# Will this change to a Trainium2 kernel pass its check?

The kernel runs 3 model parts in a row (tinyllama, hgrn, minicpm2) on the 8 cores of one Trainium2 chip. It is written with Tile and Bass and kept as a source tree under src/, which a build step joins into one file. The check builds it, runs it in the instruction-level simulator with the race detector on, and compares the outputs with a reference. The source before the change passes.

## The change

~~~diff
--- a/src/hgrn/mlp.py
+++ b/src/hgrn/mlp.py
@@ -4,19 +4,22 @@
 from src.hgrn.config import D, KT, OWNERS
 def row(cx, whole):
     return norm.gathered_row(cx, cx["sums_allxg2" + whole.name][:OWNERS], whole.groups, D, "row4", (7,), whole.name)
-def up(cx, part, whole, ring, early=False):
+def up(cx, part, whole, ring, early=0):
     x = cx["xg2_all" + whole.name]
     tokens = within(part, whole)
     hid = cx.tile("hid2", [128, 4, part.n], BF16, part.name)
     ktiles = [(k, x[:, k // 2, (k % 2) * whole.n + tokens.start : (k % 2) * whole.n + tokens.stop]) for k in range(KT)]
+    waiting = []
     for i in range(4):
         ps = cx.bank([128, 2, part.n], F32, ring)
         for side, at in enumerate((i * 128, 512 + i * 128)):
             last = matmul.accumulate(cx, [(ps[:, side], lambda k, at=at: cx.stream.ktile("wgu2", k, "wgu2_rest")[:, at : at + 128])], ktiles)
-        if early and i == 0:
-            yield last
-        glu.gated_pair(cx, ps[:], cx["row4" + whole.name][:, tokens], hid[:, i, :])
-        yield
+        waiting.append((i, ps))
+        if i >= early:
+            for j, ps in waiting:
+                glu.gated_pair(cx, ps[:], cx["row4" + whole.name][:, tokens], hid[:, j, :])
+            waiting = []
+        yield last
 def down(cx, part, ring):
     nc, hid, n = cx.nc, cx["hid2" + part.name], part.n
     out = cx.tile("part2", [128, 8, 2, n], BF16, part.name)
--- a/src/minicpm2/mix.py
+++ b/src/minicpm2/mix.py
@@ -4,12 +4,12 @@
 from src.minicpm2.plan import past
 def run(cx):
     nc, p, new_v = cx.nc, cx["p3"], cx["new_v"]
-    ps = cx.bank([128, BLOCKS, ROWS], BF16, (4,))
+    ps = cx.bank([128, BLOCKS, ROWS], BF16, (0,))
     for k in range(BLOCKS):
         transpose.to_bank(cx, ps[:, k, :], [(0, p[:, k * 128 : k * 128 + 128])])
     spread = cx.tile("spread3", [ROWS, SEQS], BF16)
     nc.vector.tensor_tensor(out=spread[:], in0=cx["own3"][:], in1=p[:, 640:641].to_broadcast([ROWS, SEQS]), op=ALU.mult)
-    new = cx.bank([SEQS, ROWS], BF16, (5,))
+    new = cx.bank([SEQS, ROWS], BF16, (1,))
     transpose.to_bank(cx, new, [(0, spread[:])])
     pT, p_new = cx.tile("pT3", [128, BLOCKS, ROWS], BF16), cx["p_new"]
     nc.vector.tensor_copy(pT[:], ps[:])
--- a/src/minicpm2/mlp.py
+++ b/src/minicpm2/mlp.py
@@ -8,8 +8,8 @@
     gate, lift = (cx.bank([SEQS, HIDDEN], F32, (n,)) for n in (4, 5))
     for k in range(KT):
         for ps, at in ((gate, 0), (lift, HIDDEN)):
-            nc.tensor.matmul(ps[:], lhsT=h[:, k // 2, k % 2, :], rhs=cx.stream.ktile("wgu3", k)[:, at : at + HIDDEN], start=k == 0, stop=k == KT - 1)
-        yield
+            last = nc.tensor.matmul(ps[:], lhsT=h[:, k // 2, k % 2, :], rhs=cx.stream.ktile("wgu3", k)[:, at : at + HIDDEN], start=k == 0, stop=k == KT - 1)
+        yield last
     side, hid = cx.tile("side3", [SEQS, HIDDEN], BF16), cx.tile("hid3", [SEQS, HIDDEN], BF16)
     nc.scalar.activation(out=side[:], in_=gate[:], func=ACT.Silu, scale=scale[:])
     nc.vector.scalar_tensor_tensor(out=hid[:], in0=lift[:], scalar=scale[:], in1=side[:], op0=ALU.mult, op1=ALU.mult)
--- a/src/schedule.py
+++ b/src/schedule.py
@@ -88,7 +88,7 @@
     cx.spare = (2, 3)
     some(turning, 6)
     go(projected)
-    summed, up, scale = finish1.reduce(cx, B, 6), mlp2.up(cx, A, A, (0, 1, 4, 5), early=True), mlp2.row(cx, A)
+    summed, up, scale = finish1.reduce(cx, B, 6), mlp2.up(cx, A, A, (0, 1, 4, 5), early=1), mlp2.row(cx, A)
     some(summed, 1)
     some(scale, 1)
     some(up, 1)
@@ -104,7 +104,6 @@
     some(up, 2)
     projected, down = project2.run(cx, TAIL, B, 6), mlp2.down(cx, A, ANY)
     some(projected, 2)
-    some(up, 1)
     go(projected, sent, up, finish1.store(cx, A, 5))
     tail = mlp2.few(cx, TAIL, TAIL, mlp2.row(cx, TAIL), (0, 1))
     cx.stream.hold(some(tail, 1))
@@ -114,23 +113,24 @@
     some(projected, 1)
     return projected, down
 def minicpm2(cx, projected, down):
-    body = (unit for stage in (mlp2.up(cx, BODY, BODY, (4, 5, 6), early=True), mlp2.down(cx, BODY, (4, 5, 6))) for unit in stage)
+    body = (unit for stage in (mlp2.up(cx, BODY, BODY, (4, 5, 6), early=2), mlp2.down(cx, BODY, (4, 5, 6))) for unit in stage)
     scale, asking, scored = mlp2.row(cx, BODY), qkv3.run(cx), scores.run(cx)
     go(projected)
     cx.stream.hold(some(asking, 1))
-    cx.stream.feed("wgu3", "wd3")
+    cx.stream.feed("wgu3")
     go(down, finish1.store(cx, B, 2), asking)
     some(scored, 1)
     some(scale, 1)
-    some(body, 1)
-    go(scale)
-    some(body, 1)
-    go(scored, mix.run(cx))
-    some(body, 5)
+    some(body, 2)
+    go(scale, scored, mix.run(cx))
+    some(body, 2)
     go(project3.run(cx))
     go(body, finish2.reduce(cx, A, A, 1), finish2.store(cx, A, 2))
     matmul.keep_warm(cx, 1024, 3)
-    go(mlp3.up(cx), mlp3.down(cx))
+    raised = mlp3.up(cx)
+    cx.stream.hold(some(raised, 1))
+    cx.stream.feed("wd3")
+    go(raised, mlp3.down(cx))
     last = finish3.run(cx)
     some(last, 1)
     go(finish2.reduce(cx, BODY, BODY, 3), finish2.store(cx, B, 2), last)
~~~

## Review

The diff changes the order of units in src/schedule.py, the PSUM banks in mix.py, and what the up generators yield. This look, taken from the hunks of src/schedule.py, asks where some, go, hold and feed come from, and what stands ahead of the changed lines.

~~~text
$ cat -n src/schedule.py | sed -n '1,80p'
1	from concourse import bass, mybir
2	from src.common import arena, consts, matmul, vectors
3	from src.common.chunks import A, B, BODY, TAIL
4	from src.common.ctx import BF16, F32, Ctx
5	from src.common.exchange import Exchange
6	from src.common.stream import Stream
7	from src.common.weave import run as go, some
8	from src.tinyllama import plan as p1, inputs, qkv as qkv1, attention, project as project1, mlp as mlp1, finish as finish1
9	from src.hgrn import plan as p2, gates, scan, project as project2, mlp as mlp2, finish as finish2
10	from src.minicpm2 import plan as p3, cache, qkv as qkv3, scores, mix, project as project3, mlp as mlp3, finish as finish3
11	LOADS = p1.LOADS + p2.LOADS + p3.LOADS
12	BUFFERS = consts.BUFFERS + p1.BUFFERS + p2.BUFFERS + p3.BUFFERS + [b for load in LOADS for b in load.buffers()]
13	EXCHANGES = p1.EXCHANGES | p2.EXCHANGES | p3.EXCHANGES
14	GROUPS = (
15	    ("mixA", "mixB", "xg1A", "xg1B", "xg1 sums A", "xg1 sums B"),
16	    ("part1A", "y0gA", "y0g sums A"),
17	    ("zA", "part1B", "xg2A", "xg2 sums A", "y0gB", "y0g sums B"),
18	    ("zT", "xg2T", "xg2 sums T", "zD", "y0A", "part2T", "x3", "xg2D", "xg2 sums D", "part2A", "y0B"),
19	    ("m", "x4", "part2D", "y1A", "y2", "y1B"),
20	)
21	ORDERED = {getattr(mybir.EngineType, e) for e in ("PE", "Activation", "DVE", "Pool", "SP")}
22	ANY = tuple(range(7))
23	def run(tc, ins, outs):
24	    places = arena.solve(BUFFERS)
25	    with tc.tile_pool(name="arena", bufs=1) as sbuf, tc.psum_pool(name="banks", bufs=1) as psum:
26	        cx = Ctx(tc, dict(ins), outs, sbuf, psum, places)
27	        owned = bass.ds((cx.pid % 6) * 256, 256)
28	        for name in ("hgrn_w_o", "minicpm2_w_o"):
29	            cx.ins[name + "_own"] = cx.ins[name][:, owned]
30	        cx.stream = Stream(cx, LOADS)
31	        with tc.manual_schedule(engines=ORDERED):
32	            start(cx)
33	            minicpm2(cx, *hgrn(cx, tinyllama(cx)))
34	            cx.exchange.finish()
35	def start(cx):
36	    consts.warm(cx)
37	    consts.identity(cx, "ident", BF16)
38	    consts.identity(cx, "ident32", F32)
39	    inputs.load_angles(cx)
40	    inputs.load(cx)
41	    cx.stream.feed("wo1")
42	    cx.stream.feed("wgu1", count=10)
43	    inputs.load_own(cx)
44	    vectors.load(cx)
45	    cx.stream.feed("wgu1")
46	    cx.exchange = Exchange(cx, [[(name, EXCHANGES[name]) for name in group] for group in GROUPS])
47	def tinyllama(cx):
48	    qkv1.run(cx)
49	    consts.build(cx)
50	    attention.run(cx, {1: lambda: attention.send(cx, A), 2: lambda: attention.send(cx, B)})
51	    vectors.turn(cx)
52	    gates.prepare(cx)
53	    p1.join_ends(cx)
54	    first, second = project1.run(cx, A, 0), project1.run(cx, B, 1)
55	    some(first, 1)
56	    some(second, 1)
57	    go(first, second)
58	    up, scale = mlp1.up_by_rows(cx, A), mlp1.row(cx, A)
59	    cx.stream.hold(some(up, 1))
60	    cx.stream.feed("wd1", "wg2", "wp2", "wgu2", "k_past")
61	    some(up, 6)
62	    some(scale, 1)
63	    some(up, 3)
64	    go(scale)
65	    some(up, 4)
66	    scale, down = mlp1.row(cx, B), mlp1.down(cx, A, ANY)
67	    some(scale, 1)
68	    go(up)
69	    up = mlp1.up(cx, B, early=True)
70	    some(up, 1)
71	    go(scale)
72	    some(up, 2)
73	    go(down)
74	    return up
75	def hgrn(cx, up):
76	    summed = finish1.reduce(cx, A, 6)
77	    some(up, 2)
78	    some(summed, 1)
79	    some(up, 1)
80	    go(summed)
~~~

The lines show that places come from arena.solve(BUFFERS), and that some and go come from src/common/weave.py; they do not show how hold and feed act. From the rest of the changed file, this look asks what order of units stands in hgrn and minicpm2.

~~~text
$ cat -n src/schedule.py | sed -n '80,145p'
80	    go(summed)
81	    go(up)
82	    cx.stream.feed("wgu2_rest")
83	    p2.join_ends(cx)
84	    go(gates.run(cx, A, (0, 1, 2, 3, 4)), scan.run(cx, A, [A]))
85	    down, projected = mlp1.down(cx, B, ANY), project2.run(cx, A, A, 6)
86	    go(down)
87	    turning = cache.turn(cx, lambda: cx.spare)
88	    cx.spare = (2, 3)
89	    some(turning, 6)
90	    go(projected)
91	    summed, up, scale = finish1.reduce(cx, B, 6), mlp2.up(cx, A, A, (0, 1, 4, 5), early=True), mlp2.row(cx, A)
92	    some(summed, 1)
93	    some(scale, 1)
94	    some(up, 1)
95	    go(summed, scale)
96	    some(up, 1)
97	    gated = gates.run(cx, B, (0, 1, 2, 3, 4))
98	    cx.stream.hold(some(gated, 1))
99	    cx.stream.feed("wd2", "wq3")
100	    go(gated)
101	    sent = scan.run(cx, B, [TAIL, BODY])
102	    some(sent, 1)
103	    qkv3.prepare(cx)
104	    some(up, 2)
105	    projected, down = project2.run(cx, TAIL, B, 6), mlp2.down(cx, A, ANY)
106	    some(projected, 2)
107	    some(up, 1)
108	    go(projected, sent, up, finish1.store(cx, A, 5))
109	    tail = mlp2.few(cx, TAIL, TAIL, mlp2.row(cx, TAIL), (0, 1))
110	    cx.stream.hold(some(tail, 1))
111	    cx.stream.feed("v_past", "wp3")
112	    go(tail, turning, finish2.reduce(cx, TAIL, TAIL, 6))
113	    projected = project2.run(cx, BODY, B, 5)
114	    some(projected, 1)
115	    return projected, down
116	def minicpm2(cx, projected, down):
117	    body = (unit for stage in (mlp2.up(cx, BODY, BODY, (4, 5, 6), early=True), mlp2.down(cx, BODY, (4, 5, 6))) for unit in stage)
118	    scale, asking, scored = mlp2.row(cx, BODY), qkv3.run(cx), scores.run(cx)
119	    go(projected)
120	    cx.stream.hold(some(asking, 1))
121	    cx.stream.feed("wgu3", "wd3")
122	    go(down, finish1.store(cx, B, 2), asking)
123	    some(scored, 1)
124	    some(scale, 1)
125	    some(body, 1)
126	    go(scale)
127	    some(body, 1)
128	    go(scored, mix.run(cx))
129	    some(body, 5)
130	    go(project3.run(cx))
131	    go(body, finish2.reduce(cx, A, A, 1), finish2.store(cx, A, 2))
132	    matmul.keep_warm(cx, 1024, 3)
133	    go(mlp3.up(cx), mlp3.down(cx))
134	    last = finish3.run(cx)
135	    some(last, 1)
136	    go(finish2.reduce(cx, BODY, BODY, 3), finish2.store(cx, B, 2), last)
~~~

How hold and feed act is open; cx.stream is built from src/common/stream.py at line 30 of src/schedule.py. This look asks how hold, feed and ktile work.

~~~text
$ cat -n src/common/stream.py | sed -n '1,80p'
1	from concourse import mybir
2	from src.common.ctx import BF16
3	RING = 4
4	class Load:
5	    def __init__(self, name, first, last, pieces):
6	        self.name, self.first, self.last, self.pieces = name, first, last, pieces
7	    def buffers(self):
8	        out = []
9	        for i, (shape, *_) in enumerate(self.pieces):
10	            size = 2
11	            for n in shape[1:]:
12	                size *= n
13	            out.append((f"{self.name}.{i}", size, self.first, self.last))
14	        return out
15	class Stream:
16	    def __init__(self, cx, loads):
17	        self.cx, self.turn, self.gate = cx, 0, None
18	        self.loads = {load.name: load for load in loads}
19	        self.arrived = {load.name: [] for load in loads}
20	        self.ring = [cx.tc.alloc_semaphore(f"weights{i}") for i in range(RING)]
21	    def feed(self, *names, count=None):
22	        for name in names:
23	            todo = self.loads[name].pieces[len(self.arrived[name]) :]
24	            for shape, fill, *prepare in todo[:count]:
25	                self._start(name, shape, fill, *prepare)
26	    def hold(self, instruction):
27	        self.gate = instruction
28	    def _start(self, name, shape, fill, prepare=None):
29	        cx, semaphore = self.cx, self.ring[self.turn % RING]
30	        self.turn += 1
31	        tile = cx.tile(f"{name}.{len(self.arrived[name])}", shape, BF16)
32	        parts = fill(cx.ins, tile)
33	        if prepare is not None:
34	            prepare(cx.nc, tile)
35	        with cx.tc.tile_critical(name="load", done={(semaphore, 16 * len(parts)): [tile]}):
36	            section = cx.tc.active_crit_inst
37	            for dst, src in parts:
38	                cx.nc.sync.dma_start(out=dst, in_=src).then_inc(semaphore, 16)
39	        if self.gate is not None:
40	            how = mybir.DependencyInfo(mybir.DependencyClass.Sync, mybir.DependencyReason.DATA)
41	            cx.tc.add_manual_dep(section, self.gate.ins.name, how, reason="weights held for an exchange")
42	            self.gate = None
43	        self.arrived[name].append(tile)
44	    def ktile(self, name, k, *more):
45	        for tile in [tile for load in (name, *more) for tile in self.arrived[load]]:
46	            if k < tile.shape[1]:
47	                return tile[:, k, :]
48	            k -= tile.shape[1]
49	        raise IndexError((name, k))
50	def by_ktiles(count, columns, chunk, parts):
51	    def piece(k, n):
52	        def fill(ins, t):
53	            out = []
54	            for at, src in parts(ins):
55	                src = src.rearrange("(kt p) n -> p kt n", p=128)[:, k : k + n]
56	                out.append((t[:, :, at : at + src.shape[2]], src))
57	            return out
58	        return [128, n, columns], fill
59	    return [piece(k, min(chunk, count - k)) for k in range(0, count, chunk)]
~~~

Stream answers hold and feed: hold keeps one instruction, lines 39-42 tie it to the next piece alone, and pieces rotate over 4 semaphores. The src/schedule.py lines show mix.run beside scores. This look, from the ctx.py import in both, asks how bank and tile share memory.

~~~text
$ cat -n src/common/ctx.py | sed -n '1,60p'
1	from concourse import mybir
2	BF16, F32, I32 = mybir.dt.bfloat16, mybir.dt.float32, mybir.dt.int32
3	ALU, ACT = mybir.AluOpType, mybir.ActivationFunctionType
4	BANK = 2048
5	class Ctx:
6	    def __init__(self, tc, ins, outs, sbuf, psum, places):
7	        self.tc, self.nc, self.ins, self.outs = tc, tc.nc, ins, outs
8	        self.sbuf, self.psum, self.places = sbuf, psum, places
9	        self.live, self.turns = {}, {}
10	        self.pid = self.nc.sync.partition_id()
11	    def tile(self, name, shape, dtype, chunk=""):
12	        place = name + chunk if name + chunk in self.places else name
13	        offset, step, slots = self.places[place]
14	        turn = self.turns.get(place, 0)
15	        self.turns[place] = turn + 1
16	        size = 2 if dtype == BF16 else 4
17	        for n in shape[1:]:
18	            size *= n
19	        assert size <= step, f"{name}: {size} bytes in a buffer of {step}"
20	        t = self.sbuf.tile(list(shape), dtype, offset=offset + (turn % slots) * step, name=f"{name}{turn}")
21	        self.live[name + chunk] = t
22	        return t
23	    def __getitem__(self, name):
24	        return self.live[name]
25	    def bank(self, shape, dtype, ring):
26	        turn = self.turns.get(ring, 0)
27	        self.turns[ring] = turn + 1
28	        return self.psum.tile(list(shape), dtype, offset=ring[turn % len(ring)] * BANK, name=f"bank{ring[turn % len(ring)]}")
~~~

Bank ownership is the question that the mix.py hunk raises first. This look, from the cx.bank calls of the diff, asks which banks each stage under src takes, and which others use banks 0 and 1, or 4, 5 and 6 in minicpm2.

~~~text
$ grep -rnE 'cx\.bank\(|cx\.spare|def to_bank|def few' src
src/minicpm2/mix.py:7:    ps = cx.bank([128, BLOCKS, ROWS], BF16, (4,))
src/minicpm2/mix.py:12:    new = cx.bank([SEQS, ROWS], BF16, (5,))
src/minicpm2/mix.py:18:    out = cx.bank([128, 6, 64], F32, (6,))
src/minicpm2/mix.py:32:    ps = cx.bank([64, 6, 128], BF16, (0,))
src/minicpm2/mlp.py:8:    gate, lift = (cx.bank([SEQS, HIDDEN], F32, (n,)) for n in (4, 5))
src/minicpm2/mlp.py:16:    ps = cx.bank([120, 4, SEQS], BF16, (6,))
src/minicpm2/mlp.py:23:    ps = cx.bank([128, 384], F32, (0,))
src/minicpm2/project.py:8:    banks = [cx.bank([128, SEQS], F32, (1 + m,)) for m in range(2)]
src/minicpm2/finish.py:9:    ps = cx.bank([128, 384], F32, (1,))
src/minicpm2/cache.py:9:        ps = cx.bank([128, BLOCKS * 128], BF16, ring())
src/minicpm2/scores.py:6:    ps = cx.bank([ROWS, 1024], F32, (2,))
src/minicpm2/qkv.py:27:    ps = cx.bank([SEQS, 320], F32, (0,))
src/minicpm2/qkv.py:49:    ps = cx.bank([64, 4, SEQS], BF16, (1,))
src/schedule.py:87:    turning = cache.turn(cx, lambda: cx.spare)
src/schedule.py:88:    cx.spare = (2, 3)
src/common/transpose.py:2:def to_bank(cx, ps, blocks, at=0):
src/common/norm.py:24:    ps = cx.bank([128, n * rows], F32, ring)
src/common/norm.py:34:    ps = cx.bank([rows, groups], F32, ring)
src/common/norm.py:44:    ps = cx.bank([rows, groups], F32, ring)
src/common/vectors.py:24:    ps = cx.bank([128, COUNT], BF16, (7,))
src/common/matmul.py:10:    ps = cx.bank([128, 512], F32, (bank,))
src/common/residual.py:7:    ps = cx.bank([128, n], F32, ring)
src/common/residual.py:20:    ps = cx.bank([1, n], F32, (7,))
src/common/residual.py:31:        ps = cx.bank([rows, 256], BF16, ring)
src/tinyllama/inputs.py:31:        ps = cx.bank([128, 384], BF16, (2, 3))
src/tinyllama/inputs.py:43:        ps = cx.bank([128, 4, 128], BF16, (0, 1))
src/tinyllama/mlp.py:21:    banks = [cx.bank([128, 2, n], F32, (i,)) for i in range(6)]
src/tinyllama/mlp.py:37:        ps = cx.bank([128, 2, n], F32, (6, 0, 1, 2, 3, 4, 5))
src/tinyllama/mlp.py:48:        ps = cx.bank([128, 2, n], F32, ring)
src/tinyllama/project.py:6:    ps = cx.bank([128, 2, n], F32, (bank,))
src/tinyllama/attention.py:9:    cx.live["mix_banks"] = [cx.bank([128, 384], F32, (4 + pair,)) for pair in range(HEADS // 2)]
src/tinyllama/attention.py:30:    banks = [cx.bank([128, keys], F32, (0, 1, 6)) for _ in range(2)]
src/tinyllama/attention.py:43:    ps = cx.bank([128, t + 1, 128], BF16, (2, 3))
src/tinyllama/qkv.py:11:    banks = [cx.bank([128, 384], F32, (b,)) for b in BANKS]
src/tinyllama/qkv.py:39:    ps = cx.bank([128, 64], BF16, (7,))
src/tinyllama/qkv.py:45:    swapped = cx.bank([128, m, width], F32, (7,))
src/hgrn/gates.py:14:        ps[name] = cx.bank([128, n], F32, (bank,))
src/hgrn/mlp.py:13:        ps = cx.bank([128, 2, part.n], F32, ring)
src/hgrn/mlp.py:25:        ps = cx.bank([128, 2, n], F32, ring)
src/hgrn/mlp.py:35:def few(cx, part, whole, scale, banks):
(43 lines in all)
~~~

The diff moves the first two banks of mix.py to 0 and 1; mix stays directly behind scores, as in line 128 of src/schedule.py. This look asks who writes and reads those two banks in mix.py, and what the rest of the file allocates.

~~~text
$ cat -n src/minicpm2/mix.py | sed -n '1,50p'
1	from src.common import transpose
2	from src.common.ctx import ALU, BF16, F32
3	from src.minicpm2.config import BLOCKS, ROWS, SEQS
4	from src.minicpm2.plan import past
5	def run(cx):
6	    nc, p, new_v = cx.nc, cx["p3"], cx["new_v"]
7	    ps = cx.bank([128, BLOCKS, ROWS], BF16, (4,))
8	    for k in range(BLOCKS):
9	        transpose.to_bank(cx, ps[:, k, :], [(0, p[:, k * 128 : k * 128 + 128])])
10	    spread = cx.tile("spread3", [ROWS, SEQS], BF16)
11	    nc.vector.tensor_tensor(out=spread[:], in0=cx["own3"][:], in1=p[:, 640:641].to_broadcast([ROWS, SEQS]), op=ALU.mult)
12	    new = cx.bank([SEQS, ROWS], BF16, (5,))
13	    transpose.to_bank(cx, new, [(0, spread[:])])
14	    pT, p_new = cx.tile("pT3", [128, BLOCKS, ROWS], BF16), cx["p_new"]
15	    nc.vector.tensor_copy(pT[:], ps[:])
16	    nc.scalar.copy(p_new[:SEQS], new[:])
17	    yield
18	    out = cx.bank([128, 6, 64], F32, (6,))
19	    nc.vector.memset(out[:], 0.0)
20	    for q in range(6):
21	        for k in range(BLOCKS + 1):
22	            for i in range(4):
23	                b = 4 * q + i
24	                weights, values = (pT[:, k], past(cx, "v_past", b, k)) if k < BLOCKS else (p_new, new_v[:])
25	                nc.tensor.matmul(out[32 * i : 32 * i + 3, q, :], lhsT=weights[:, 3 * b : 3 * b + 3], rhs=values, start=k == 0, stop=k == BLOCKS)
26	    yield
27	    _send(cx, out)
28	def _send(cx, out):
29	    nc = cx.nc
30	    m4 = cx.tile("m4", [128, 6, 64], BF16)
31	    nc.vector.tensor_copy(m4[:], out[:])
32	    ps = cx.bank([64, 6, 128], BF16, (0,))
33	    for q in range(6):
34	        transpose.to_bank(cx, ps[:, q, :], [(0, m4[:, q, :])])
35	    mA, mB = cx.tile("mA", [128, SEQS], BF16), cx.tile("mB", [64, SEQS], BF16)
36	    for g, to in enumerate((mA[0:64], mA[64:128], mB[:])):
37	        src = ps[:].rearrange("p q (i r) -> p q i r", r=32)[:, :, :, g]
38	        nc.vector.tensor_copy(to.rearrange("p (q i) -> p q i", i=4), src)
39	    cx.exchange.send_192("m", cx["m_full"], cx["m_half"], mA[:], mB[:])
~~~

ctx.py lines 25-28 show that a bank is a fixed 2048-byte offset with a turn per ring; mix.py takes 6 for out and 0 again in _send. Lifetimes of SBUF tiles remain open, from cx.places and p2, p3 of src/schedule.py. This look asks which lifetimes the hgrn plan gives.

~~~text
$ grep -rnE . src/hgrn/plan.py
1:from src.common.chunks import A, B, BODY, TAIL
2:from src.common.ctx import BF16, F32
3:from src.common.stream import Load, by_ktiles
4:from src.hgrn.config import KT
5:BUFFERS = [
6:    ("half_bias", 8, "in", "gatesB"), ("bias_o", 512, "in", "proj2B"), ("ones_row", 384, "in", "proj2B"),
7:    ("row3", 768, "gatesA", "gatesB", 2), ("gate_pre", 768, "gatesA", "gatesB", 2), ("gate_tanh", 768, "gatesA", "gatesB", 2),
8:    ("keep", 768, "gatesA", "gatesB", 4), ("leave", 768, "gatesA", "gatesB", 2), ("feed", 768, "gatesA", "gatesB", 4),
9:    ("lift2", 768, "gatesA", "gatesB", 2), ("side2", 384, "gatesA", "gatesB", 4), ("trail", 768, "gatesA", "gatesB", 4),
10:    ("z", 384, "gatesA", "mix", 4), ("z_full", 3072, "upB", "tail"), ("z_half", 3456, "upB", "tail"), ("z_fullT", 384, "gatesB", "tail"), ("z_halfT", 448, "gatesB", "tail"),
11:    ("xn2", 1536, "downB", "proj3", 3), ("xg2", 768, "downB", "mix", 3), ("xg2_allA", 6144, "upB", "proj3"), ("xg2_allT", 768, "gatesB", "proj3"), ("xg2_allD", 5376, "gatesB", "proj3"),
12:    ("row4", 768, "mid", "proj3", 3), ("hid2", 1536, "mid", "proj3", 3),
13:    ("part2A", 6144, "up2", "up3"), ("part2T", 768, "up2", "up3"), ("part2D", 5376, "up2", "up3"), ("recv2A", 6144, "gatesB", "proj3"), ("recv2T", 768, "gatesB", "proj3"), ("recv2D", 5376, "tail", "up3"),
14:    ("y1", 1536, "up2", "fin3"), ("x3", 100, "up2", "up3"), ("x3_all", 832, "gatesB", "qkv3"),
15:]
16:def rows_192(name):
17:    def fill(ins, t):
18:        src = ins[name]
19:        whole = src.rearrange("(c r) n -> r c n", r=192)
20:        pairs = src.rearrange("(j h r) n -> h r j n", h=2, r=192)
21:        return [(t[:, 0:8], whole[0:128]), (t[0:64, 8:12], pairs[0, 128:192]), (t[64:128, 8:12], pairs[1, 128:192])]
22:    return [([128, KT, 256], fill)]
23:_gate_up = by_ktiles(KT, 1024, 1, lambda ins: [(0, ins["hgrn_w_mgate"]), (512, ins["hgrn_w_mup"])])
24:LOADS = [
25:    Load("wg2", "upA", "gatesB", by_ktiles(KT, 640, 2, lambda ins: [(0, ins["hgrn_w_f"]), (256, ins["hgrn_w_u"]), (448, ins["hgrn_w_y"])])),
26:    Load("wp2", "upA", "proj2B", rows_192("hgrn_w_o_own")),
27:    Load("wgu2", "upA", "proj3", _gate_up[:3]),
28:    Load("wgu2_rest", "gatesA", "proj3", _gate_up[3:]),
29:    Load("wd2", "gatesB", "proj3", by_ktiles(4, 1536, 1, lambda ins: [(0, ins["hgrn_w_mdown"])])),
30:]
31:def join_ends(cx):
32:    for t in cx.stream.arrived["wg2"]:
33:        cx.nc.scalar.copy(t[:, :, 192:256], t[:, :, 384:448])
34:def _part(c):
35:    return {
36:        "z": [("z_full", c.name, [128, 8, c.n], BF16), ("z_half", c.name, [128, 9, c.n], BF16)],
37:        "xg2": [("xg2_all", c.name, [128, 8, 2 * c.n], BF16)],
38:        "xg2 sums ": [("sums_all", "xg2" + c.name, [8, c.n], F32)],
39:        "part2": [("recv2", c.name, [128, 8, 2 * c.n], BF16)],
40:    }
(43 lines in all)
~~~

The wd3 feed of the diff moves past project3 and body. This look, from the p3 import in src/schedule.py, asks which lifetimes the minicpm2 plan gives to wgu3, wd3 and the tiles of mix.py.

~~~text
$ grep -rnE . src/minicpm2/plan.py
1:from src.common.ctx import BF16
2:from src.common.stream import Load, by_ktiles
3:from src.hgrn.plan import rows_192
4:from src.minicpm2.config import BLOCKS, KT, PAIRS, SEQS
5:BUFFERS = [
6:    ("kT3", PAIRS * 642 * 2, "mid", "scores"),
7:    ("h3", KT * 24 * 2, "qkv3", "qkv3"), ("flat3", 1280, "qkv3", "qkv3"), ("angles3", 128, "up2", "qkv3"),
8:    ("rot3", 1024, "qkv3", "qkv3", 3), ("turned3", 512, "qkv3", "qkv3"), ("new_v", 128, "up2", "mix"),
9:    ("qz", 1880, "up2", "scores"), ("own3", 48, "up2", "mix"), ("spread3", 48, "mix", "mix"),
10:    ("p3", 1284, "scores", "mix"), ("pT3", 720, "mix", "mix"), ("p_new", 144, "up2", "mix"),
11:    ("m4", 768, "mix", "mix"), ("mA", 48, "mix", "fin3"), ("mB", 48, "mix", "fin3"),
12:    ("m_full", 384, "tail", "proj3"), ("m_half", 448, "tail", "proj3"),
13:    ("xn3", 192, "proj3", "proj3"), ("sq3", 96, "proj3", "proj3"), ("x4", 100, "up2", "fin3"), ("x4_all", 832, "tail", "fin3"),
14:    ("h4", KT * 24 * 2, "up3", "up3"), ("side3", 960, "up3", "up3"), ("hid3", 960, "up3", "up3"), ("hidT3", 192, "up3", "up3"),
15:    ("part3", 768, "up3", "fin3"), ("y2", 768, "fin3", "fin3"), ("recv3", 6144, "tail", "fin3"),
16:]
17:STEP = 3
18:def _past(name):
19:    def piece(b):
20:        def fill(ins, t):
21:            return [(t[:], ins[name].rearrange("b h (p k) e -> p (b h) (k e)", k=BLOCKS)[:, b : b + STEP])]
22:        return [128, STEP, BLOCKS * 64], fill
23:    return [piece(b) for b in range(0, SEQS, STEP)]
24:def past(cx, name, b, k):
25:    return cx.stream.arrived[name][b // STEP][:, b % STEP, k * 64 : k * 64 + 64]
26:def _down(ins, t):
27:    return [(t[:], ins["minicpm2_w_down"].rearrange("(k p) n -> p k n", p=120))]
28:LOADS = [
29:    Load("k_past", "upA", "proj2B", _past("minicpm2_k_past")),
30:    Load("wq3", "gatesB", "qkv3", by_ktiles(KT, 320, 4, lambda ins: [(at, ins["minicpm2_w_" + x]) for at, x in ((0, "q"), (192, "k"), (256, "v"))])),
31:    Load("v_past", "tail", "mix", _past("minicpm2_v_past")),
32:    Load("wp3", "tail", "proj3", rows_192("minicpm2_w_o_own")),
33:    Load("wgu3", "qkv3", "up3", by_ktiles(KT, 960, 1, lambda ins: [(0, ins["minicpm2_w_gate"]), (480, ins["minicpm2_w_up"])])),
34:    Load("wd3", "qkv3", "up3", [([120, 4, 1536], _down)]),
35:]
36:EXCHANGES = {
37:    "m": [("m_full", "", [128, 8, SEQS], BF16), ("m_half", "", [128, 9, SEQS], BF16)],
38:    "x4": [("x4_all", "", [128, 8, 50], BF16)],
39:    "y2": [("recv3", "", [128, 8, 384], BF16)],
40:}
~~~

The units of down in hgrn/mlp.py now follow project3.run in the order of src/schedule.py. This look asks in which unit down sends part2, and what it allocates and reads.

~~~text
$ cat -n src/hgrn/mlp.py | sed -n '1,60p'
1	from src.common import glu, matmul, norm
2	from src.common.chunks import within
3	from src.common.ctx import ACT, ALU, BF16, F32
4	from src.hgrn.config import D, KT, OWNERS
5	def row(cx, whole):
6	    return norm.gathered_row(cx, cx["sums_allxg2" + whole.name][:OWNERS], whole.groups, D, "row4", (7,), whole.name)
7	def up(cx, part, whole, ring, early=False):
8	    x = cx["xg2_all" + whole.name]
9	    tokens = within(part, whole)
10	    hid = cx.tile("hid2", [128, 4, part.n], BF16, part.name)
11	    ktiles = [(k, x[:, k // 2, (k % 2) * whole.n + tokens.start : (k % 2) * whole.n + tokens.stop]) for k in range(KT)]
12	    for i in range(4):
13	        ps = cx.bank([128, 2, part.n], F32, ring)
14	        for side, at in enumerate((i * 128, 512 + i * 128)):
15	            last = matmul.accumulate(cx, [(ps[:, side], lambda k, at=at: cx.stream.ktile("wgu2", k, "wgu2_rest")[:, at : at + 128])], ktiles)
16	        if early and i == 0:
17	            yield last
18	        glu.gated_pair(cx, ps[:], cx["row4" + whole.name][:, tokens], hid[:, i, :])
19	        yield
20	def down(cx, part, ring):
21	    nc, hid, n = cx.nc, cx["hid2" + part.name], part.n
22	    out = cx.tile("part2", [128, 8, 2, n], BF16, part.name)
23	    nc.gpsimd.memset(out[:, OWNERS:], 0.0)
24	    for s in range(OWNERS):
25	        ps = cx.bank([128, 2, n], F32, ring)
26	        for m in range(2):
27	            at = s * 256 + m * 128
28	            matmul.accumulate(cx, [(ps[:, m], lambda k, at=at: cx.stream.ktile("wd2", k)[:, at : at + 128])], [(k, hid[:, k, :]) for k in range(4)])
29	        (nc.scalar.copy if s % 2 else nc.vector.tensor_copy)(out[:, s], ps[:])
30	        yield
31	    _send(cx, part, out)
32	def _send(cx, part, out):
33	    recv = cx["recv2" + part.name]
34	    cx.exchange.send("part2" + part.name, [(recv[:], out[:].rearrange("p s m t -> p s (m t)"), "R p S f -> S p R f")], form="rearrange")
35	def few(cx, part, whole, scale, banks):
36	    nc, x, n, tokens = cx.nc, cx["xg2_all" + whole.name], part.n, within(part, whole)
37	    hid = cx.tile("hid2", [128, 4, n], BF16, part.name)
38	    ktiles = [(k, x[:, k // 2, (k % 2) * whole.n + tokens.start : (k % 2) * whole.n + tokens.stop]) for k in range(KT)]
39	    ps = cx.bank([128, 2, 4, n], F32, (banks[0],))
40	    for side in range(2):
41	        for i in range(4):
42	            at = side * 512 + i * 128
43	            last = matmul.accumulate(cx, [(ps[:, side, i], lambda k: cx.stream.ktile("wgu2", k, "wgu2_rest")[:, at : at + 128])], ktiles)
44	    yield last
45	    for _ in scale:
46	        pass
47	    row = cx["row4" + whole.name][:, tokens].unsqueeze(1).to_broadcast([128, 8, n])
48	    pre, side = cx.tile("pre", [128, 2, 4, n], F32), cx.tile("side", [128, 4, n], BF16)
49	    nc.vector.tensor_tensor(out=pre[:].rearrange("p s i t -> p (s i) t"), in0=ps[:].rearrange("p s i t -> p (s i) t"), in1=row, op=ALU.mult)
50	    nc.scalar.activation(out=side[:], in_=pre[:, 0], func=ACT.Silu)
51	    nc.vector.tensor_tensor(out=hid[:], in0=side[:], in1=pre[:, 1], op=ALU.mult)
52	    out = cx.tile("part2", [128, 8, 2, n], BF16, part.name)
53	    nc.gpsimd.memset(out[:, OWNERS:], 0.0)
54	    ps = cx.bank([128, OWNERS, 2, n], F32, (banks[1],))
55	    for s in range(OWNERS):
56	        for m in range(2):
57	            at = s * 256 + m * 128
58	            matmul.accumulate(cx, [(ps[:, s, m], lambda k: cx.stream.ktile("wd2", k)[:, at : at + 128])], [(k, hid[:, k, :]) for k in range(4)])
59	    nc.vector.tensor_copy(out[:, :OWNERS], ps[:])
60	    _send(cx, part, out)
~~~

The exchange groups of src/schedule.py lines 14-20 list m, x4 and part2D in one group. This look, from the Exchange import there, asks which semaphores the sends use and whether their order matters.

~~~text
$ cat -n src/common/exchange.py | sed -n '1,80p'
1	from concourse import mybir
2	from concourse.replica_groups import get_cc_xor_peer_info
3	from src.common.ctx import F32
4	GROUPS = [list(range(8))]
5	ARMS = 256
6	FROM_ALL = "recv3"
7	DRAM = "dram"
8	SLOTS = 64
9	ROWS = "R p f -> S p R f"
10	class Exchange:
11	    def __init__(self, cx, groups):
12	        self.cx, self.groups, self.at, self.todo, self.unread = cx, groups, -1, [], {}
13	        self._open_next()
14	    def _open_next(self):
15	        self.at += 1
16	        if self.at == len(self.groups):
17	            return
18	        cx, group = self.cx, self.groups[self.at]
19	        self.todo = [name for name, _ in group]
20	        self._settle()
21	        landing = [self._landing(*tile) for _, tiles in group for tile in tiles]
22	        slots = SLOTS if self.at == 0 else 2 * len(landing)
23	        self.opening = cx.tc.collective(replica_groups=GROUPS, shared_outs=landing, sems=slots, stream=f"group{self.at % 2}")
24	        self.cc = self.opening.__enter__()
25	        self.free = list(self.cc.sems)
26	    def _landing(self, buffer, chunk, shape, dtype):
27	        cx = self.cx
28	        if buffer != DRAM:
29	            tile = cx.tile(buffer, shape, dtype, chunk)
30	            if buffer == FROM_ALL:
31	                cx.nc.gpsimd.memset(tile[:], 0.0)
32	            return tile[:]
33	        cx.live[DRAM + chunk] = cx.nc.dram_tensor(f"landing_{chunk}", list(shape), dtype)
34	        return cx[DRAM + chunk][:, :, :]
35	    def _sent(self, name):
36	        assert self.todo.pop(0) == name, name
37	        if not self.todo:
38	            self.opening.__exit__(None, None, None)
39	            self._open_next()
40	    def _settle(self, loose=2):
41	        for key in list(self.unread)[: max(len(self.unread) - loose, 0)]:
42	            cc, slot, count, sources = self.unread.pop(key)
43	            cc.wait_inc(slot, count, acquire_for_writing=sources, block_collective=True)
44	    def finish(self):
45	        self._settle(0)
46	    def send(self, name, parts, form="repeat"):
47	        assert self.todo[0] == name, (self.todo, name)
48	        self._settle(3)
49	        cc, arrived, read = self.cc, self.free.pop(), self.free.pop()
50	        total = 0
51	        for dst, src, pattern in parts:
52	            total += cc.remote_dma_broadcast_einops(dst, src, remote_sem=arrived, local_sem=read, **{form: pattern})
53	        cc.wait_inc(arrived, total, acquire=[dst for dst, _, _ in parts])
54	        count = len(parts) * self.cx.nc.gpsimd.remote_dma_broadcast_local_sem_inc
55	        self.unread[name] = (cc, read, count, [src for _, src, _ in parts])
56	        self._sent(name)
57	    def send_192(self, name, full, half, sent_full, sent_half):
58	        self.send(name, [(full, sent_full, ROWS), (half[0:64, 1:9], sent_half, ROWS), (half[64:128, 0:8], sent_half, ROWS)])
59	    def send_words(self, name, dst, src):
60	        self.send(name, [(dst[:].bitcast(F32), src[:].bitcast(F32), ROWS)])
61	    def send_to_rank0(self, name, dst, slot, src):
62	        assert self.todo[0] == name, (self.todo, name)
63	        cx, cc, arrived = self.cx, self.cc, self.free.pop()
64	        for arm in cx.tc.SwitchCoreId([mybir.EngineType.Pool], n=ARMS):
65	            rank = arm.logical % 8
66	            peer = _route(arm, rank, 0)
67	            for to, what in zip(slot(rank), src):
68	                cc.remote_dma(to, what, remote_sem=arrived, pid=peer.peer_pid, routing_id=peer.peer_routing_id, dma_engine_mask=peer.peer_dma_mask)
69	            if rank == 0:
70	                engines = len(src) * sum(bin(_route(arm, r, 0).peer_dma_mask).count("1") for r in range(8))
71	                cc.wait_inc(arrived, engines, acquire=[dst])
72	        self._sent(name)
73	def _route(arm, sender, receiver):
74	    return get_cc_xor_peer_info(arm.logical - arm.logical % 8 + sender, sender ^ receiver, node_id_4=arm.node_id_4)
~~~

down in hgrn/mlp.py sends part2 only after its OWNERS units, and Exchange.send line 47 asserts the name order: part2D must precede y1A. This look, from the import of weave in src/schedule.py, asks whether go alternates generators or runs each to its end.

~~~text
$ grep -rnE . src/common/weave.py
1:def run(*stages):
2:    for stage in stages:
3:        for _ in stage:
4:            pass
5:def some(stage, units):
6:    out = None
7:    for _ in range(units):
8:        out = next(stage, None)
9:    return out
~~~

This look, from the finish2 calls of the diff and Exchange.send, asks where yields and sends stand in src/hgrn/finish.py.

~~~text
$ grep -rnE '^def |yield|send|assert|OWNERS =|cx\.tile\(|for .* in .*:$' src/hgrn/finish.py
5:def reduce(cx, part, whole, bank):
6:    y = cx.live.get("y1") or cx.tile("y1", [128, 2, 384], BF16)
10:        _send_tail(cx, y[:, :, part.lo : part.lo + part.n])
11:    yield
12:def _send_tail(cx, y):
14:    x3, sq = cx["x3"], cx.tile("sq", [128, 2, 24], BF16)
18:    cx.exchange.send_words("x3", cx["x3_all"], x3)
19:def store(cx, chunk, bank):
21:    yield
~~~

The grep of weave.py shows that run exhausts each stage in turn and some returns the last yielded value; in hgrn/finish.py the one printed send call is in _send_tail. Lines not read: the arena solver, glu.gated_pair and the start of mlp3.up.

## Verdict

1. The change delays the gating of hgrn/mlp.py up, moves mix.py from banks 4 and 5 to 0 and 1, moves two units of BODY down behind project3, and feeds wd3 later.
2. Banks: with early=2 the first two BODY banks, from ring (4,5,6), are filled and, within some(body,2), wait for row4. The old mix banks 4 and 5 would now take a bank whose reader is not yet emitted. The new ones do not: scores takes 2 and 3 (scores.py:6), and qkv3, whose banks are 0 and 1, is exhausted before. Which of 4, 5, 6 the ring turn starts at matters for mix.py:18, which takes 6. Turn: line 26 of ctx.py counts per ring, and ring (4,5,6) is likely first used by BODY up, so it holds 4 and 5; 6 is free and is read by _send before the third unit.
3. Order: weave.run is sequential, so scale is emitted before any flush at i=2, and p3 before mix.
4. Exchange: the group wants m, x4, part2D, y1A. mix, project3, then body exhausted before store A likely keep it.
5. wd3: its place lasts qkv3 to up3, and its gate is the lift matmul of the first mlp3 unit, which likely needs no wd3. hid2 and wd2 end at proj3, but down already ran past project3 before; the first up3-only tiles likely come in mlp3. The arena was not read, so this stays open.
6. The bank risk weighs most and comes out safe.

Forecast: passes.

## The check

~~~text
tile_stack_tinyllama_hgrn_minicpm2.py: 41 modules, 1426 lines
Relative error of output 0 in the simulator: 4.647e-03
Relative error of output 1 in the simulator: 6.338e-03
Relative error of output 2 in the simulator: 6.594e-03
1 passed
~~~

## What the pass rests on

The check passed; src/ now has mix.py on banks 0 and 1, while ctx.bank places by offset and up keeps two banks unread. The safety likely rests on that choice. This look, from psum.tile in ctx.py, asks how Tile treats a new tile over one whose readers come later.

~~~text
$ grep -rnE '[Ww]aiting for tile|overlap|same offset|still live|implicit.*release|tile slot|released? (when|after|before)' lib/concourse/tile.py
(library or docs, not printed)
~~~

This look, from the tile pool and manual_schedule calls in src/schedule.py, asks whether docs/ say when a slot is released.

~~~text
$ grep -rnE 'deadlock|tile slot|released? (when|after|before|once)|last (use|access|reader)' docs
(library or docs, not printed)
~~~

The grep in lib/concourse/tile.py showed nothing on slots; in docs/trainium-docs/programming-models/02-tile.md line 48 speaks of offset tiles that may overlap and the waits added. This look reads around it and asks whether accesses to the older tile after the newer allocation count among those waits.

~~~text
$ cat -n docs/trainium-docs/programming-models/02-tile.md | sed -n '40,98p'
(library or docs, not printed)
~~~

The other side of the rule for overlapping tiles is the consumer of the banks. This look, from the glu.gated_pair call in up of src/hgrn/mlp.py, asks which engine reads the waiting bank.

~~~text
$ cat -n src/common/glu.py | sed -n '1,40p'
1	from src.common.ctx import ACT, ALU, BF16, F32
2	def silu_scaled(cx, ps, scale, out):
3	    nc, (rows, n) = cx.nc, ps.shape
4	    pre = cx.tile("pre", [128, n], F32)
5	    nc.vector.tensor_tensor(out=pre[:rows], in0=ps, in1=scale, op=ALU.mult)
6	    nc.scalar.activation(out=out, in_=pre[:rows], func=ACT.Silu)
7	def gated_pair(cx, ps, scale, out):
8	    nc, n = cx.nc, ps.shape[2]
9	    pre, side = cx.tile("pre", [128, 2, n], F32), cx.tile("side", [128, n], BF16)
10	    nc.vector.tensor_tensor(out=pre[:], in0=ps, in1=scale.unsqueeze(1).to_broadcast([128, 2, n]), op=ALU.mult)
11	    nc.scalar.activation(out=side[:], in_=pre[:, 0], func=ACT.Silu)
12	    nc.vector.tensor_tensor(out=out, in0=side[:], in1=pre[:, 1], op=ALU.mult)
13	def gated_split(cx, ps, scale, out):
14	    nc, n = cx.nc, ps.shape[1]
15	    pre, lift, side = cx.tile("pre", [64, n], F32), cx.tile("lift", [64, n], BF16), cx.tile("side", [64, n], BF16)
16	    nc.vector.tensor_tensor(out=pre[:], in0=ps[0:64], in1=scale[0:64], op=ALU.mult)
17	    nc.scalar.activation(out=side[:], in_=pre[:], func=ACT.Silu)
18	    nc.vector.tensor_tensor(out=lift[:], in0=ps[64:128], in1=scale[64:128], op=ALU.mult)
19	    nc.vector.tensor_tensor(out=out, in0=side[:], in1=lift[:], op=ALU.mult)
~~~

02-tile.md answers that the first write on shared bytes waits for the last use of the tile written earlier; glu.py line 10 shows the vector engine reading the bank. Does placing the transposed weights of mix.py in bank 4 again make the build refuse the kernel?

mix.py takes bank 0 for the transposed p3 so that it keeps off bank 4, which the first unit of BODY up likely fills before mix and gated_pair reads only after it. With bank 4, the first transpose waits for the last use of the older tile, the tensor_tensor of glu.py line 10. That stands on the vector engine behind the tensor_copy of mix.py line 15, which itself waits for the transposes. Tile's scheduler should find this cycle at the build, before any core runs.

~~~diff
--- a/src/minicpm2/mix.py
+++ b/src/minicpm2/mix.py
@@ -4,7 +4,7 @@
 from src.minicpm2.plan import past
 def run(cx):
     nc, p, new_v = cx.nc, cx["p3"], cx["new_v"]
-    ps = cx.bank([128, BLOCKS, ROWS], BF16, (0,))
+    ps = cx.bank([128, BLOCKS, ROWS], BF16, (4,))
     for k in range(BLOCKS):
         transpose.to_bank(cx, ps[:, k, :], [(0, p[:, k * 128 : k * 128 + 128])])
     spread = cx.tile("spread3", [ROWS, SEQS], BF16)
~~~

Deadlock at the build is likely: Tile's scheduler should report a wait for a tile slot of bank4 by the first transpose of mix.py, lines 8-9, held by the bank that gated_pair of the first BODY unit still has to read.

~~~text
tile_stack_tinyllama_hgrn_minicpm2.py: 41 modules, 1426 lines
E   concourse.bass_interp.DeadlockException: Deadlock detected!
E   Tile bank4_3893 (needed by I-3894, InstMatmult from src/common/transpose.py:6) is waiting for a slot of tag 'offset=8192 bytes=2048 bufs=1 align_bytes=32' of pool 'banks' (bufs=1); all of that tag's slots are held by bank4_3838.
E   If the tiles on a line above must be live at the same time, raise bufs= for their tag or give some of them another tag.
E   If tiles on the same bytes must be live at the same time, give one of them other bytes, for example with offset= or a larger ring window.
Core 0 deadlocked waiting for tile slot bank4_3893 (space=PSUM, bytes=262144, tag=Some("offset=8192 bytes=2048 bufs=1 align_bytes=32_banks_98")) in I-3894
(cores stuck: [0]; every core's waits and its program are in check.log)
1 failed
~~~

## Why

With early=2, the first two BODY units of up (src/hgrn/mlp.py) leave their banks unread until the third unit, and src/schedule.py runs mix before it. The changed src/minicpm2/mix.py puts its transposed weights in bank 0, and that version passed. With only that bank set back to 4, Tile's scheduler stopped the build: bank4_3893, needed by a matmul of src/common/transpose.py:6, waited for the slot held by bank4_3838. The holder is likely the first BODY bank, whose gated_pair read stands on the vector engine behind mix's tensor_copy of the transposes; the message does not name it. The runs do not isolate bank 1, the wd3 feed or the moved down units. In these runs, mix built where its transposes took a bank with no reader still to be issued, and deadlocked where such a reader likely came after mix.

Read before the verdict: src/schedule.py:1-80, src/schedule.py:80-145, src/common/stream.py:1-80, src/common/ctx.py:1-60, src/minicpm2/mix.py:1-50, src/hgrn/mlp.py:1-60, src/common/exchange.py:1-80.
